# Will this change to a Trainium2 kernel pass its check?

The kernel runs 3 model parts in a row (switch, bloom560, glmedge) on the 8 cores of one Trainium2 chip. It is written with Tile and Bass and kept as a source tree under src/, which a build step joins into one file. The check builds it, runs it in the instruction-level simulator with the race detector on, and compares the outputs with a reference. The source before the change passes.

## The change

~~~diff
--- a/src/bloom560/sections.py
+++ b/src/bloom560/sections.py
@@ -86,7 +86,9 @@
         mlp.pick_rows(k, 0)
         gelu = mlp.up(k, 1)
         nc.scalar.preload_act_table_set(LN_EXP)
-        sums = glm_front.sum_rows(k, mlp.rows_down(k, mlp.pick_rows(k, 1, gelu)), lambda: mlp.down(k, 1, 0, range(4), gelu, start=True))
+        picked = mlp.pick_rows(k, 1, gelu)
+        mlp.down(k, 1, 0, range(2), gelu, start=True)
+        sums = glm_front.sum_rows(k, mlp.rows_down(k, picked), lambda: mlp.down(k, 1, 0, range(2, 4), gelu))
         finished(k, k.act, "ps", "hid2", "cols", "part2", "pq3")
         finished(k, k.dve, "pq3")
         up.multiply(range(2))
--- a/src/common/exchange.py
+++ b/src/common/exchange.py
@@ -14,6 +14,7 @@
 class Relay:
     def __init__(self, k, cc):
         self.k, self.cc, self.sems, self.leaving, self.moved = k, cc, list(cc.sems), [], []
+        self.sent, self.gone = self.take(2)
     def take(self, n):
         taken, self.sems = self.sems[:n], self.sems[n:]
         return taken
@@ -26,36 +27,40 @@
             for (out, in_), sem in zip(pairs, sems):
                 cc.wait_inc(sem, engines(back, in_).bit_count(), acquire=[out])
     def send(self, out, in_, **pattern):
-        local, sem = self.take(2)
-        self.cc.wait_inc(sem, self.cc.remote_dma_broadcast_einops(out, in_, remote_sem=sem, local_sem=local, **pattern), acquire=[out])
-        self.leaving.append((local, in_))
+        (sem,) = self.take(1)
+        self.cc.wait_inc(sem, self.cc.remote_dma_broadcast_einops(out, in_, remote_sem=sem, local_sem=self.sent, **pattern), acquire=[out])
+        self.leaving.append(in_)
     def settle(self):
-        for local, in_ in self.leaving:
-            self.cc.wait_inc(local, self.k.nc.gpsimd.remote_dma_broadcast_local_sem_inc, acquire_for_writing=[in_], block_collective=True)
+        if self.leaving:
+            inc = self.k.nc.gpsimd.remote_dma_broadcast_local_sem_inc * len(self.leaving)
+            self.cc.wait_inc(self.sent, inc, acquire_for_writing=self.leaving, block_collective=True)
         self.leaving = []
     def move(self, moves):
-        cc, sems, local = self.cc, self.take(len(moves)), self.take(len(moves))
+        n, cc = len(moves), self.cc
+        sems = self.take(min(n, 2))
         for arm in self.k.tc.SwitchCoreId([mybir.EngineType.Pool], n=128):
             rank = arm.logical % 8
             info = lambda of, r: get_cc_xor_peer_info(of, r, node_id_4=arm.node_id_4)
-            for i, (part, every, place) in enumerate(moves):
-                if rank:
-                    peer = info(arm.logical, rank)
-                    cc.remote_dma(place(rank), part, remote_sem=sems[i], local_sem=local[i], pid=peer.peer_pid, routing_id=peer.peer_routing_id, dma_engine_mask=engines(peer, part, i, len(moves)))
-                else:
-                    cc.wait_inc(sems[i], sum(engines(info(arm.logical ^ r, r), part, i, len(moves)).bit_count() for r in range(1, 8)), acquire=[every])
-        self.moved += [(sem, part, i, len(moves)) for i, ((part, _, _), sem) in enumerate(zip(moves, local))]
+            total = lambda i: sum(engines(info(arm.logical ^ r, r), moves[i][0], i, n).bit_count() for r in range(1, 8))
+            for i, (part, _, place) in enumerate(moves if rank else ()):
+                peer = info(arm.logical, rank)
+                cc.remote_dma(place(rank), part, remote_sem=sems[-(i == n - 1)], local_sem=self.gone, pid=peer.peer_pid, routing_id=peer.peer_routing_id, dma_engine_mask=engines(peer, part, i, n))
+            for sem, which in zip(sems, (range(n - 1), [n - 1])[-len(sems) :] if not rank else ()):
+                cc.wait_inc(sem, sum(map(total, which)), acquire=[moves[i][1] for i in which])
+        self.moved += [(part, i, n) for i, (part, _, _) in enumerate(moves)]
     def end(self):
         self.settle()
         for arm in self.k.tc.SwitchCoreId([mybir.EngineType.Pool], n=128) if self.moved else ():
             rank = arm.logical % 8
-            for sem, part, i, of in self.moved if rank else ():
-                mask = engines(get_cc_xor_peer_info(arm.logical, rank, node_id_4=arm.node_id_4), part, i, of)
-                self.cc.wait_inc(sem, mask.bit_count(), acquire_for_writing=[part])
+            if rank:
+                peer = get_cc_xor_peer_info(arm.logical, rank, node_id_4=arm.node_id_4)
+                left = sum(engines(peer, part, i, n).bit_count() for part, i, n in self.moved)
+                self.cc.wait_inc(self.gone, left, acquire_for_writing=[part for part, _, _ in self.moved])
 @contextmanager
-def relay(k, outs, moves, sends):
-    outs = outs + [every for _, every, _ in moves]
-    with k.tc.collective(replica_groups=CORES, shared_outs=outs, sems=len(outs) + sends + len(moves), stream="swap") as cc:
+def relay(k, outs, moves):
+    sems = len(outs) + sum(min(len(call), 2) for call in moves) + 2
+    outs = outs + [every for call in moves for _, every, _ in call]
+    with k.tc.collective(replica_groups=CORES, shared_outs=outs, sems=sems, stream="swap") as cc:
         to = Relay(k, cc)
         yield to
         to.end()
--- a/src/glmedge/config.py
+++ b/src/glmedge/config.py
@@ -1,5 +1,5 @@
 D, R, F = 2048, 1024, 768
 KT, FT = R // 128, F // 128
 EPS = 1e-6
-PIECES = (slice(0, 512), slice(512, 1024), slice(1024, 1536), slice(1536, 1792), slice(1792, 2048))
+PIECES = (slice(0, 512), slice(512, 1024), slice(1024, 1536), slice(1536, 2048))
 
--- a/src/glmedge/mlp.py
+++ b/src/glmedge/mlp.py
@@ -3,7 +3,7 @@
 from src.common.kernel import ACTF, ALU
 from src.common.order import finished
 from src.glmedge.config import FT, KT, PIECES
-BANKS = (2, 7, 3, 4, 5)
+BANKS = (2, 7, 3, 4)
 class Fold:
     def __init__(self, k, w):
         self.k, self.w, self.ticks = k, w, {}
--- a/src/glmedge/sections.py
+++ b/src/glmedge/sections.py
@@ -10,9 +10,9 @@
         act="ps gate3 x4 zeros",
         dve="ps gate3 hid3",
     ):
-        touch(k, act="y2_1 y2_3", dve="y2_0 y2_2 y2_4", spare=None)
+        touch(k, act="y2_1 y2_3", dve="y2_0 y2_2", spare=None)
         finished(k, k.act, "y2_1", "y2_3")
-        finished(k, k.dve, "y2_0", "y2_2", "y2_4")
+        finished(k, k.dve, "y2_0", "y2_2")
         k.nc.scalar.preload_act_table_set("silu_and_others")
         turned = mlp.turn(k)
         bloom_mlp.down(k, 0, 1, range(10, FT))
@@ -20,13 +20,13 @@
         finished(k, k.pe, "hid2", "pr_1", "wd2_2", "wd2_3")
         mlp.down(k, mlp.gate_up(k, turned))
 def finish(k):
-    with section(k, "glm_sum", pe="ps same16 parts3_0 parts3_1 parts3_2 parts3_3 parts3_4 pick3 y1b_0 y1b_1", act="ps zeros", dve="ps"):
+    with section(k, "glm_sum", pe="ps same16 parts3_0 parts3_1 parts3_2 parts3_3 pick3 y1b_0 y1b_1", act="ps zeros", dve="ps"):
         touch(k, spare=6)
         for n in range(2):
             mlp.residual(k, n)
             mlp.add_up(k, n)
-        for n in range(2, 5):
+        for n in range(2, 4):
             mlp.residual(k, n)
-        for n in range(2, 5):
+        for n in range(2, 4):
             mlp.add_up(k, n)
 
--- a/src/schedule.py
+++ b/src/schedule.py
@@ -26,7 +26,7 @@
         exchange(k, [(a.got2[:], a.mix2[:])], rearrange=HEADS)
         bloom.project(k)
         outs = [a.h3p[:], a.prq3[0:32, :], a.pr_0[:], a.x4n[:], a.pr_1[:]]
-        with relay(k, outs, y0.moves(), sends=1) as to:
+        with relay(k, outs, [y0.moves()]) as to:
             to.swap([(a.h3p[:], a.h3t[:])])
             to.move(y0.moves())
             bloom.neighbour(k)
@@ -39,7 +39,7 @@
         bloom.feed(k)
         on_rank0(k, y0.store)
         parts = [(getattr(a, f"parts3_{n}")[:], getattr(a, f"part3_{n}")[:]) for n in range(len(glm_mlp.PIECES))]
-        with relay(k, [out for out, _ in parts], y1.moves(0) + y1.moves(1) + y2.moves(), sends=len(parts)) as to:
+        with relay(k, [out for out, _ in parts], [y1.moves(0), y1.moves(1), y2.moves()]) as to:
             to.move(y1.moves(0))
             on_rank0(k, lambda: y1.store(0))
             glm.feed(k)
~~~

## Review

The diff changes Relay semaphores in src/common/exchange.py, merges the last two PIECES, and splits an mlp.down call in src/bloom560/sections.py. What do the current Relay and engines in src/common/exchange.py look like?

~~~text
$ cat -n src/common/exchange.py | sed -n '1,80p'
1	from contextlib import contextmanager
2	from concourse import mybir
3	from concourse.replica_groups import get_cc_xor_peer_info
4	from src.common.arena import BF
5	from src.common.kernel import CORES
6	def exchange(k, parts, **pattern):
7	    sent = k.nc.gpsimd.remote_dma_broadcast_local_sem_inc * len(parts)
8	    with k.tc.collective(replica_groups=CORES, shared_outs=[out for out, _ in parts], sems=len(parts) + 1) as cc:
9	        local, sems = cc.sems[0], cc.sems[1:]
10	        for (out, in_), sem in zip(parts, sems):
11	            inc = cc.remote_dma_broadcast_einops(out, in_, remote_sem=sem, local_sem=local, **pattern)
12	            cc.wait_inc(sem, inc, acquire=[out])
13	        cc.wait_inc(local, sent, acquire_for_writing=[in_ for _, in_ in parts], block_collective=True)
14	class Relay:
15	    def __init__(self, k, cc):
16	        self.k, self.cc, self.sems, self.leaving, self.moved = k, cc, list(cc.sems), [], []
17	    def take(self, n):
18	        taken, self.sems = self.sems[:n], self.sems[n:]
19	        return taken
20	    def swap(self, pairs):
21	        cc, sems = self.cc, self.take(len(pairs))
22	        for arm in self.k.tc.SwitchCoreId([mybir.EngineType.Pool], n=128):
23	            peer, back = (get_cc_xor_peer_info(x, 1, node_id_4=arm.node_id_4) for x in (arm.logical, arm.logical ^ 1))
24	            for (out, in_), sem in zip(pairs, sems):
25	                cc.remote_dma(out, in_, remote_sem=sem, pid=peer.peer_pid, routing_id=peer.peer_routing_id, dma_engine_mask=engines(peer, in_))
26	            for (out, in_), sem in zip(pairs, sems):
27	                cc.wait_inc(sem, engines(back, in_).bit_count(), acquire=[out])
28	    def send(self, out, in_, **pattern):
29	        local, sem = self.take(2)
30	        self.cc.wait_inc(sem, self.cc.remote_dma_broadcast_einops(out, in_, remote_sem=sem, local_sem=local, **pattern), acquire=[out])
31	        self.leaving.append((local, in_))
32	    def settle(self):
33	        for local, in_ in self.leaving:
34	            self.cc.wait_inc(local, self.k.nc.gpsimd.remote_dma_broadcast_local_sem_inc, acquire_for_writing=[in_], block_collective=True)
35	        self.leaving = []
36	    def move(self, moves):
37	        cc, sems, local = self.cc, self.take(len(moves)), self.take(len(moves))
38	        for arm in self.k.tc.SwitchCoreId([mybir.EngineType.Pool], n=128):
39	            rank = arm.logical % 8
40	            info = lambda of, r: get_cc_xor_peer_info(of, r, node_id_4=arm.node_id_4)
41	            for i, (part, every, place) in enumerate(moves):
42	                if rank:
43	                    peer = info(arm.logical, rank)
44	                    cc.remote_dma(place(rank), part, remote_sem=sems[i], local_sem=local[i], pid=peer.peer_pid, routing_id=peer.peer_routing_id, dma_engine_mask=engines(peer, part, i, len(moves)))
45	                else:
46	                    cc.wait_inc(sems[i], sum(engines(info(arm.logical ^ r, r), part, i, len(moves)).bit_count() for r in range(1, 8)), acquire=[every])
47	        self.moved += [(sem, part, i, len(moves)) for i, ((part, _, _), sem) in enumerate(zip(moves, local))]
48	    def end(self):
49	        self.settle()
50	        for arm in self.k.tc.SwitchCoreId([mybir.EngineType.Pool], n=128) if self.moved else ():
51	            rank = arm.logical % 8
52	            for sem, part, i, of in self.moved if rank else ():
53	                mask = engines(get_cc_xor_peer_info(arm.logical, rank, node_id_4=arm.node_id_4), part, i, of)
54	                self.cc.wait_inc(sem, mask.bit_count(), acquire_for_writing=[part])
55	@contextmanager
56	def relay(k, outs, moves, sends):
57	    outs = outs + [every for _, every, _ in moves]
58	    with k.tc.collective(replica_groups=CORES, shared_outs=outs, sems=len(outs) + sends + len(moves), stream="swap") as cc:
59	        to = Relay(k, cc)
60	        yield to
61	        to.end()
62	def on_rank0(k, work, *engines):
63	    for arm in k.tc.SwitchCoreId([mybir.EngineType.SP, *engines], n=128):
64	        if arm.logical % 8 == 0:
65	            work()
66	def engines(peer, part, i=0, of=1):
67	    bits = [1 << b for b in range(16) if peer.peer_dma_mask >> b & 1]
68	    n = max(1, min(part.shape[0] // 4, len(bits)))
69	    if n < len(bits):
70	        n = min(n, len(bits) // min(of, 4))
71	    first = n * i % len(bits)
72	    return sum(bits[first : first + n])
73	class Rows:
74	    def __init__(self, k, tiles, out):
75	        rows, at, self.k, self.parts = out[:, :].rearrange("(b r j) f -> b r j f", b=4, r=8), 0, k, []
76	        for tile in tiles:
77	            n = tile.shape[1]
78	            self.parts.append((tile, k.nc.dram_tensor(f"{tile.name}_all", [4, 8, 32, n], BF), rows[:, :, :, at : at + n]))
79	            at += n
80	    def own(self):
~~~

The diff alone does not show the schedule. In what order does src/schedule.py run the relays, moves, sends and stores?

~~~text
$ cat -n src/schedule.py | sed -n '1,80p'
1	from concourse import mybir
2	from src.bloom560 import sections as bloom
3	from src.common.exchange import Blocks, Rows, exchange, on_rank0, relay
4	from src.glmedge import mlp as glm_mlp
5	from src.glmedge import sections as glm
6	from src.switch import sections as switch
7	from src.switch.fallback import fallback, read_flag
8	HEADS, ROWS = "R p S t -> S p R t", "R (S j) a f -> S (R j) a f"
9	def run(k):
10	    a = k.a
11	    y0, y1 = Rows(k, [a.y0b], k.outs[0]), Rows(k, [a.y1b_0, a.y1b_1], k.outs[1])
12	    y2 = Blocks(k, glm_mlp.pieces(k), a.y2all, k.outs[2])
13	    with k.tc.manual_schedule():
14	        switch.attend(k)
15	        exchange(k, [(a.got1a[0:64], a.mix1a[0:64]), (a.got1b[64:128], a.mix1b[64:128])], rearrange=HEADS)
16	        switch.dispatch(k)
17	        exchange(k, [(a.sent_in[:], a.sent[:])], rearrange=ROWS, sizes=dict(j=16))
18	        switch.expert(k)
19	        exchange(k, [(a.back_in[:], a.back[:])], rearrange=ROWS, sizes=dict(j=16))
20	        fallback(k, read_flag(k))
21	        bloom.begin(k)
22	        quarters = enumerate((a.zall2_0, a.zall2_1, a.zall2_2, a.zall2_3))
23	        exchange(k, [(out[:].rearrange("p r k t -> p r (k t)"), a.z2t[:, b, :, :].rearrange("p k t -> p (k t)")) for b, out in quarters], repeat="R p f -> S p R f")
24	        bloom.attend(k)
25	        y0.own()
26	        exchange(k, [(a.got2[:], a.mix2[:])], rearrange=HEADS)
27	        bloom.project(k)
28	        outs = [a.h3p[:], a.prq3[0:32, :], a.pr_0[:], a.x4n[:], a.pr_1[:]]
29	        with relay(k, outs, y0.moves(), sends=1) as to:
30	            to.swap([(a.h3p[:], a.h3t[:])])
31	            to.move(y0.moves())
32	            bloom.neighbour(k)
33	            to.swap([(a.prq3[0:32, :], a.pq3[32:64, :])])
34	            to.swap([(a.pr_0[:], a.pp_0[:])])
35	            bloom.rows(k)
36	            to.send(a.x4n[:], a.z4[1:32:2, :], repeat="R j f -> S (R j) f")
37	            to.settle()
38	            to.swap([(a.pr_1[:], a.pp_1[:])])
39	        bloom.feed(k)
40	        on_rank0(k, y0.store)
41	        parts = [(getattr(a, f"parts3_{n}")[:], getattr(a, f"part3_{n}")[:]) for n in range(len(glm_mlp.PIECES))]
42	        with relay(k, [out for out, _ in parts], y1.moves(0) + y1.moves(1) + y2.moves(), sends=len(parts)) as to:
43	            to.move(y1.moves(0))
44	            on_rank0(k, lambda: y1.store(0))
45	            glm.feed(k)
46	            to.move(y1.moves(1))
47	            on_rank0(k, lambda: (y1.store(1), y1.own()))
48	            for part in parts:
49	                to.send(*part, rearrange="R (S j) f -> S (R j) f", sizes=dict(j=16))
50	            glm.finish(k)
51	            y2.own()
52	            to.move(y2.moves())
53	        on_rank0(k, y2.store, mybir.EngineType.Activation)
~~~

The diff alone does not show how BANKS and PIECES are used. Which PSUM banks and tiles does src/glmedge/mlp.py take per piece?

~~~text
$ cat -n src/glmedge/mlp.py | sed -n '1,80p'
1	from src.common.arena import BF
2	from src.common.columns import eight
3	from src.common.kernel import ACTF, ALU
4	from src.common.order import finished
5	from src.glmedge.config import FT, KT, PIECES
6	BANKS = (2, 7, 3, 4, 5)
7	class Fold:
8	    def __init__(self, k, w):
9	        self.k, self.w, self.ticks = k, w, {}
10	    def multiply(self, tiles=range(KT), on_dve=False):
11	        k, s, v, w = self.k, self.k.nc.scalar, self.k.nc.vector, self.w
12	        for t in tiles:
13	            x, g = w[:, 0, t, :], eight(k.a, "glmedge_g_m", t)
14	            self.ticks[t] = (k.dve, k.dve(v.tensor_scalar_mul(x, x, g))) if on_dve else (k.act, k.act(s.activation(x, x, ACTF.Copy, scale=g)))
15	    def add(self, tiles=range(KT), done=0):
16	        k, v, w = self.k, self.k.nc.vector, self.w
17	        for t in tiles:
18	            if t >= done:
19	                counter, tick = self.ticks[t]
20	                counter.wait(v, tick)
21	            last = v.scalar_tensor_tensor(w[:, 0, t, :], w[:, 1, t, :], eight(k.a, "glmedge_g_m", t, 1), w[:, 0, t, :], op0=ALU.mult, op1=ALU.add)
22	        k.dve(last)
23	def turn(k):
24	    nc, a, act = k.nc, k.a, k.act
25	    ticks = []
26	    for half, bank in enumerate((5, 6)):
27	        out = a.bank(bank, dtype=BF)[:, 0:512]
28	        for t in range(4):
29	            last = nc.tensor.transpose(out[:, 128 * t : 128 * t + 128], a.x4n[:, 4 * half + t :: KT], a.ident[:])
30	        k.pe.wait(nc.scalar, k.pe(last))
31	        ticks.append(act(nc.scalar.copy(a.x4[:, 4 * half : 4 * half + 4, :], out.rearrange("p (k r) -> p k r", k=4))))
32	    return ticks
33	def gate_up(k, turned):
34	    nc, a, pe, v, s, dve, act = k.nc, k.a, k.pe, k.nc.vector, k.nc.scalar, k.dve, k.act
35	    hid = a.hid3[:].rearrange("p m t -> p (m t)")
36	    ticks = []
37	    for i, w in enumerate((a.w3g, a.w3u)):
38	        for first, n in ((0, 4), (4, 2)):
39	            for m in range(first, first + n):
40	                out = a.bank(3 + 2 * i + first // 4)[:, 128 * (m % 4) : 128 * (m % 4) + 128]
41	                for t in range(KT):
42	                    act.wait(nc.tensor, turned[i or t // 4])
43	                    last = nc.tensor.matmul(out, w[:, 0, t, m::FT], a.x4[:, t, :], start=t == 0, stop=t == KT - 1)
44	            tick = pe(last)
45	            pe.wait(v if i else s, tick)
46	            lo, hi = 128 * first, 128 * (first + n)
47	            if i == 0:
48	                gate = act(s.activation(a.gate3[:, lo:hi], a.bank(3 + first // 4)[:, 0 : hi - lo], ACTF.Silu))
49	            else:
50	                act.wait(v, gate)
51	                ticks.append(dve(v.tensor_tensor(hid[:, lo:hi], a.gate3[:, lo:hi], a.bank(5 + first // 4)[:, 0 : hi - lo], op=ALU.mult)))
52	    return ticks
53	def down(k, hid):
54	    nc, a, pe = k.nc, k.a, k.pe
55	    for n, cols in enumerate(PIECES):
56	        out = a.bank(BANKS[n])[:, 0 : cols.stop - cols.start]
57	        for m in range(FT):
58	            k.dve.wait(nc.tensor, hid[m // 4])
59	            last = nc.tensor.matmul(out, a.hid3[:, m, :], a.wd3[:, m, cols], start=m == 0, stop=m == FT - 1)
60	        eng, c, copy = (nc.scalar, k.act, nc.scalar.copy) if n % 2 else (nc.vector, k.dve, nc.vector.tensor_copy)
61	        pe.wait(eng, pe(last))
62	        c(copy(getattr(a, f"part3_{n}")[:], out), by=2)
63	        finished(k, c, f"part3_{n}", before=1)
64	def rows(n):
65	    return slice(32 * (n // 2), 32 * (n // 2) + 16)
66	def pieces(k):
67	    return [(getattr(k.a, f"y2_{n}")[rows(n), :], cols) for n, cols in enumerate(PIECES)]
68	def total(k, n):
69	    return k.a.bank(n % 2)[rows(n), 0 : PIECES[n].stop - PIECES[n].start]
70	def residual(k, n):
71	    cols, y1b = slice(PIECES[n].start % 1024, (PIECES[n].stop - 1) % 1024 + 1), (k.a.y1b_0, k.a.y1b_1)
72	    k.nc.tensor.matmul(total(k, n), k.a.pick3[0:32, :], y1b[cols.start // 512][0:32, cols.start % 512 : (cols.stop - 1) % 512 + 1], start=True, stop=False)
73	def add_up(k, n):
74	    nc, a = k.nc, k.a
75	    tick = k.pe(nc.tensor.matmul(total(k, n), a.same16[:], getattr(a, f"parts3_{n}")[:], start=False, stop=True))
76	    eng, c, copy = (nc.scalar, k.act, nc.scalar.copy) if n % 2 else (nc.vector, k.dve, nc.vector.tensor_copy)
77	    k.pe.wait(eng, tick)
78	    c(copy(getattr(a, f"y2_{n}")[rows(n), :], total(k, n)), by=2)
79	    finished(k, c, f"y2_{n}", before=1)
~~~

src/common/exchange.py lines 6 to 72 showed the old separate local semaphores; src/schedule.py lines 29 to 52 showed both relays; src/glmedge/mlp.py line 6 and line 56 showed the banks. Hazards: counts on the shared sent and gone semaphores, grouped remote waits, memory of the widened piece 3, and banks of the earlier down call. What do Rows and Blocks put into moves?

~~~text
$ cat -n src/common/exchange.py | sed -n '73,150p'
73	class Rows:
74	    def __init__(self, k, tiles, out):
75	        rows, at, self.k, self.parts = out[:, :].rearrange("(b r j) f -> b r j f", b=4, r=8), 0, k, []
76	        for tile in tiles:
77	            n = tile.shape[1]
78	            self.parts.append((tile, k.nc.dram_tensor(f"{tile.name}_all", [4, 8, 32, n], BF), rows[:, :, :, at : at + n]))
79	            at += n
80	    def own(self):
81	        for tile, _, rows in self.parts:
82	            self.k.nc.sync.dma_start(out=rows[:, 0, :, :], in_=tile[:])
83	    def moves(self, i=0):
84	        tile, every, _ = self.parts[i]
85	        return [(tile[:], every[:, :, :, :], lambda rank: every[:, rank, :, :])]
86	    def store(self, i=0):
87	        _, every, rows = self.parts[i]
88	        pieces = lambda rows: rows.rearrange("r j f -> r (j f)").rearrange("r (c e) -> c r e", e=2048)
89	        sync = self.k.nc.sync
90	        if len(self.parts) > 1:
91	            out, in_ = (x.rearrange("b r j f -> (r j) b f") for x in (rows[:, 1:, :, :], every[:, 1:, :, :]))
92	            sync.dma_start(out=out, in_=in_)
93	            return
94	        for b in range(4):
95	            sync.dma_start(out=pieces(rows[b, 1:, :, :]), in_=pieces(every[b, 1:, :, :]))
96	class Blocks:
97	    def __init__(self, k, pieces, every, out):
98	        self.k, self.pieces, self.every, self.out = k, pieces, every, out
99	    def own(self):
100	        for piece, cols in self.pieces:
101	            self.k.nc.sync.dma_start(out=self.out[0:16, cols], in_=piece)
102	    def moves(self):
103	        place = lambda cols: lambda rank: self.every[16 * rank : 16 * rank + 16, cols]
104	        return [(piece, self.every[:, cols], place(cols)) for piece, cols in self.pieces]
105	    def store(self):
106	        last = self.pieces[-1][1]
107	        for cols in (slice(0, last.start), last):
108	            self.k.nc.scalar.dma_start(out=self.out[16:, cols], in_=self.every[16:, cols])
~~~

src/glmedge/mlp.py lines 53 to 79 showed its uses of PIECES, and the bloom side is unread. What stands around the split down call in src/bloom560/sections.py?

~~~text
$ cat -n src/bloom560/sections.py | sed -n '40,119p'
40	        warm(k, 3, 6)
41	        rest(k, "z2t")
42	        load.load_up(k, (3,))
43	        load.load_row_biases(k)
44	        load.load_down(k, range(4))
45	        glm_load.load_gate(k, range(EARLIER))
46	        attention.attention(k)
47	EARLIER = 1
48	def project(k):
49	    nc = k.nc
50	    with section(
51	        k, "bloom_outproj",
52	        pe="ps zeros ones brow2 ident y0b got2 wo2 z3 hid2 wu2_0 wu2_1 wu2_2 wu2_3 wd2_0 wd2_1",
53	        act="ps zeros mv2 shift2 z3 colv hid2 cols",
54	        dve="ps st2 mv2 shift2 z3 colv x3r",
55	    ):
56	        touch(k, pe="wo2 wu2_0 wu2_1 wu2_2 wu2_3 wd2_0 wd2_1", act="hid2", dve="z3 h3t x3r")
57	        rest(k, "mix2")
58	        glm_load.load_gate(k, range(EARLIER, 8))
59	        outproj.begin(k)
60	        warm(k, 2, 4)
61	        ticks = outproj.project(k)
62	        ready = outproj.norm(k, ticks)
63	        finished(k, k.act, "h3t")
64	        finished(k, k.dve, "h3t")
65	        for lo, _ in outproj.HALVES:
66	            biased = outproj.row_bias(k, 1, lo)
67	        kept = glm_front.keep_rows(k, k.pe(biased))
68	        gelu = mlp.up(k, 0, ready)
69	        k.act.wait(nc.sync, gelu[0])
70	        glm_load.load_up(k)
71	        glm_load.load_down(k)
72	        k.dve.wait(nc.tensor, kept)
73	        mlp.down(k, 0, 0, range(EARLY), gelu)
74	EARLY = 6
75	def neighbour(k):
76	    nc, v = k.nc, k.nc.vector
77	    with section(
78	        k, "bloom_neighbour",
79	        pe="ps h3p hid2 hr2 wu2_0 wu2_1 wu2_2 wu2_3 wd2_0 wd2_1 wd2_2 wd2_3",
80	        act="colv w3u",
81	        dve="ps colv w3g",
82	    ):
83	        gate, up = glm_mlp.Fold(k, k.a.w3g), glm_mlp.Fold(k, k.a.w3u)
84	        gate.multiply(on_dve=True)
85	        gate.add()
86	        mlp.pick_rows(k, 0)
87	        gelu = mlp.up(k, 1)
88	        nc.scalar.preload_act_table_set(LN_EXP)
89	        sums = glm_front.sum_rows(k, mlp.rows_down(k, mlp.pick_rows(k, 1, gelu)), lambda: mlp.down(k, 1, 0, range(4), gelu, start=True))
90	        finished(k, k.act, "ps", "hid2", "cols", "part2", "pq3")
91	        finished(k, k.dve, "pq3")
92	        up.multiply(range(2))
93	        glm_front.add_kept(k, sums)
94	        finished(k, k.dve, "part2", "x3r", "hid2", "hr2")
95	        mlp.round_partial(k, 0, mlp.down(k, 1, 0, range(4, FT), stop=True))
96	        mlp.down(k, 1, 1, range(3), start=True)
97	def rows(k):
98	    with section(
99	        k, "bloom_rows",
100	        pe="ps hid2 wd2_0 wd2_1 wd2_2 wd2_3",
101	        act="zeros colv w3u r3 gate3 y1r",
102	        dve="colv w3u x3r prq3 y1r r3",
103	    ):
104	        up = glm_mlp.Fold(k, k.a.w3u)
105	        glm_front.normalize(k)
106	        finished(k, k.dve, "z4")
107	        up.multiply(range(2, 8))
108	        mlp.round_partial(k, 1, mlp.down(k, 1, 1, range(3, FT), stop=True))
109	        finished(k, k.dve, "ps")
110	        up.add(range(2), done=2)
111	        mlp.down(k, 0, 0, range(EARLY, FT))
112	def feed(k):
113	    with section(
114	        k, "bloom_mlp",
115	        pe="ps ident hid2 pr_0 wd2_0 wd2_1 wd2_2",
116	        dve="w3u colv",
117	    ):
118	        rest(k, "z4")
119	        mlp.round_own(k, 0, mlp.add_partial(k, 0))
~~~

src/glmedge/mlp.py lines 62 and 78 build names such as part3_ and y2_ from the piece number. Where in src/ are those tiles, PIECES and the y2 and parts3 names placed or named?

~~~text
$ grep -rnE 'PIECES|part3|parts3|y2_|y2all|y1b|BANKS' src
src/bloom560/mlp.py:6:BANKS = ((None, 2, 7, 3), (4, 5, 6, 3))
src/bloom560/mlp.py:10:    for g, number in enumerate(BANKS[side]):
src/bloom560/mlp.py:58:    k.dve(k.nc.vector.tensor_copy((k.a.y1b_0, k.a.y1b_1)[half][:], k.a.ps[:, lo:hi]), by=2)
src/bloom560/mlp.py:59:    finished(k, k.dve, f"y1b_{half}", before=1)
src/bloom560/plan.py:18:    **stack(A0 + 38_944, ("y1b_0", [512], BF), ("y1b_1", [512], BF), ("brow2", [2, 1024], BF), end=A0 + 45_088),
src/schedule.py:11:    y0, y1 = Rows(k, [a.y0b], k.outs[0]), Rows(k, [a.y1b_0, a.y1b_1], k.outs[1])
src/schedule.py:12:    y2 = Blocks(k, glm_mlp.pieces(k), a.y2all, k.outs[2])
src/schedule.py:41:        parts = [(getattr(a, f"parts3_{n}")[:], getattr(a, f"part3_{n}")[:]) for n in range(len(glm_mlp.PIECES))]
src/glmedge/config.py:4:PIECES = (slice(0, 512), slice(512, 1024), slice(1024, 1536), slice(1536, 1792), slice(1792, 2048))
src/glmedge/sections.py:13:        touch(k, act="y2_1 y2_3", dve="y2_0 y2_2 y2_4", spare=None)
src/glmedge/sections.py:14:        finished(k, k.act, "y2_1", "y2_3")
src/glmedge/sections.py:15:        finished(k, k.dve, "y2_0", "y2_2", "y2_4")
src/glmedge/sections.py:23:    with section(k, "glm_sum", pe="ps same16 parts3_0 parts3_1 parts3_2 parts3_3 parts3_4 pick3 y1b_0 y1b_1", act="ps zeros", dve="ps"):
src/glmedge/mlp.py:5:from src.glmedge.config import FT, KT, PIECES
src/glmedge/mlp.py:6:BANKS = (2, 7, 3, 4, 5)
src/glmedge/mlp.py:55:    for n, cols in enumerate(PIECES):
src/glmedge/mlp.py:56:        out = a.bank(BANKS[n])[:, 0 : cols.stop - cols.start]
src/glmedge/mlp.py:62:        c(copy(getattr(a, f"part3_{n}")[:], out), by=2)
src/glmedge/mlp.py:63:        finished(k, c, f"part3_{n}", before=1)
src/glmedge/mlp.py:67:    return [(getattr(k.a, f"y2_{n}")[rows(n), :], cols) for n, cols in enumerate(PIECES)]
src/glmedge/mlp.py:69:    return k.a.bank(n % 2)[rows(n), 0 : PIECES[n].stop - PIECES[n].start]
src/glmedge/mlp.py:71:    cols, y1b = slice(PIECES[n].start % 1024, (PIECES[n].stop - 1) % 1024 + 1), (k.a.y1b_0, k.a.y1b_1)
src/glmedge/mlp.py:72:    k.nc.tensor.matmul(total(k, n), k.a.pick3[0:32, :], y1b[cols.start // 512][0:32, cols.start % 512 : (cols.stop - 1) % 512 + 1], start=True, stop=False)
src/glmedge/mlp.py:75:    tick = k.pe(nc.tensor.matmul(total(k, n), a.same16[:], getattr(a, f"parts3_{n}")[:], start=False, stop=True))
src/glmedge/mlp.py:78:    c(copy(getattr(a, f"y2_{n}")[rows(n), :], total(k, n)), by=2)
src/glmedge/mlp.py:79:    finished(k, c, f"y2_{n}", before=1)
src/glmedge/plan.py:2:from src.glmedge.config import PIECES
src/glmedge/plan.py:6:    **stack(A0 + 22_016, *((f"part3_{n}", [p.stop - p.start], BF) for n, p in enumerate(PIECES))),
src/glmedge/plan.py:7:    **stack(WU2 + 16_384, *((f"parts3_{n}", [p.stop - p.start], BF) for n, p in enumerate(PIECES)), end=WU2 + 24_576),
src/glmedge/plan.py:11:    **stack(WU2 + 24_576, ("y2all", [2048], BF), *((f"y2_{n}", [p.stop - p.start], BF) for n, p in enumerate(PIECES))),
~~~

The grep showed BANKS in src/bloom560/mlp.py, and neighbour is at src/bloom560/sections.py line 75. Which banks, starts and waits do the split down call and rows_down use?

~~~text
$ cat -n src/bloom560/mlp.py | sed -n '1,66p'
1	from src.bloom560.config import FT, KT
2	from src.bloom560.outproj import HALVES
3	from src.common.columns import turned
4	from src.common.kernel import ACTF
5	from src.common.order import finished
6	BANKS = ((None, 2, 7, 3), (4, 5, 6, 3))
7	def up(k, side, ready=None):
8	    nc, a, pe, act, s = k.nc, k.a, k.pe, k.act, k.nc.scalar
9	    x, ticks = (a.h3t, a.h3p)[side], []
10	    for g, number in enumerate(BANKS[side]):
11	        first = number is None
12	        out = [a.bank(3 + m)[:, 0:128] if first else a.bank(number)[:, 128 * m : 128 * m + 128] for m in range(4)]
13	        if (side, g) == (0, 3):
14	            act.wait(nc.tensor, ticks[0])
15	        steps = [(m, t) for m in range(4) for t in range(KT)]
16	        for m, t in sorted(steps, key=lambda step: step[1]) if first else steps:
17	            if first:
18	                ready[t][0].wait(nc.tensor, ready[t][1])
19	            w = getattr(a, f"wu2_{t // 2}")
20	            last = nc.tensor.matmul(out[m], w[:, t % 2, 512 * g + m : 512 * g + 512 : 4], x[:, t, :], start=t == 0, stop=t == KT - 1)
21	        pe.wait(s, pe(last))
22	        for m in range(4):
23	            last = s.activation(a.hid2[:, FT * side + 4 * g + m, :], out[m], ACTF.Gelu_apprx_tanh, bias=turned(a, "bloom560_b_up", 4 * m + g))
24	        ticks.append(act(last))
25	    return ticks
26	def down(k, side, half, tiles, ticks=None, start=False, stop=False):
27	    nc, a, (lo, hi) = k.nc, k.a, HALVES[half]
28	    out = a.bank((2, 7)[half]) if side else a.ps[:, lo:hi]
29	    for m in tiles:
30	        if ticks:
31	            k.act.wait(nc.tensor, ticks[m // 4])
32	        w = getattr(a, f"wd2_{m // 4}")
33	        last = nc.tensor.matmul(out, a.hid2[:, FT * side + m, :], w[:, m % 4, lo:hi], start=start and m == 0, stop=stop and m == FT - 1, skip_group_check=not side)
34	    return k.pe(last)
35	def pick_rows(k, side, ticks=None):
36	    v, a, picked, cols = k.nc.vector, k.a, [], slice(16 * side, 16 * side + 16)
37	    for i, tick in enumerate(ticks or [0]):
38	        n = 4 if ticks else FT
39	        k.act.wait(v, tick)
40	        picked.append(k.dve(v.tensor_copy(a.hr2[:, n * i : n * i + n, cols], a.hid2[:, FT * side + n * i : FT * side + n * i + n, 1:32:2])))
41	    return picked
42	def rows_down(k, picked):
43	    nc, a, done = k.nc, k.a, []
44	    for half, (lo, hi) in enumerate(HALVES):
45	        for m in range(FT):
46	            k.dve.wait(nc.tensor, picked[m // 4])
47	            out, w = a.bank(4 + half)[32 * (m % 4) : 32 * (m % 4) + 32, :], getattr(a, f"wd2_{m // 4}")
48	            last = nc.tensor.matmul(out, a.hr2[:, m, :], w[:, m % 4, lo:hi], start=m < 4, stop=m >= FT - 4)
49	        done.append(k.pe(last))
50	    return done
51	def round_partial(k, half, tick):
52	    k.pe.wait(k.nc.vector, tick)
53	    k.dve(k.nc.vector.tensor_copy((k.a.pp_0, k.a.pp_1)[half][:], k.a.bank((2, 7)[half])), by=2)
54	    finished(k, k.dve, f"pp_{half}", before=1)
55	def round_own(k, half, tick):
56	    lo, hi = HALVES[half]
57	    k.pe.wait(k.nc.vector, tick)
58	    k.dve(k.nc.vector.tensor_copy((k.a.y1b_0, k.a.y1b_1)[half][:], k.a.ps[:, lo:hi]), by=2)
59	    finished(k, k.dve, f"y1b_{half}", before=1)
60	def add_partial(k, half):
61	    lo, hi = HALVES[half]
62	    return k.pe(k.nc.tensor.matmul(k.a.ps[:, lo:hi], k.a.ident[:], (k.a.pr_0, k.a.pr_1)[half][:], start=False, stop=True, skip_group_check=True))
~~~

neighbour takes sum_rows from glm_front. Which files and lines define it and the helpers section, finished, rest, touch, stack and bank?

~~~text
$ grep -rnE 'def (sum_rows|keep_rows|add_kept|section|finished|rest|touch|stack|bank|warm|wait|__call__)\b|glm_front' src
src/bloom560/sections.py:8:from src.glmedge import front as glm_front
src/bloom560/sections.py:37:        glm_front.constants(k)
src/bloom560/sections.py:67:        kept = glm_front.keep_rows(k, k.pe(biased))
src/bloom560/sections.py:89:        sums = glm_front.sum_rows(k, mlp.rows_down(k, mlp.pick_rows(k, 1, gelu)), lambda: mlp.down(k, 1, 0, range(4), gelu, start=True))
src/bloom560/sections.py:93:        glm_front.add_kept(k, sums)
src/bloom560/sections.py:105:        glm_front.normalize(k)
src/switch/front.py:15:    def wait(self, engine, *key):
src/common/warm.py:2:def warm(k, bank, n):
src/common/warm.py:6:def touch(k, pe="", act="", dve="", bank=7, spare=6):
src/common/arena.py:31:    def bank(self, b, n=1, dtype=F32):
src/common/arena.py:34:def stack(base, *items, end=BYTES):
src/common/stream.py:28:def rest(k, name):
src/common/order.py:6:    def __call__(self, ins, by=1):
src/common/order.py:10:    def wait(self, engine, tick):
src/common/order.py:16:def finished(k, counter, *names, before=0):
src/common/order.py:19:def section(k, name, **uses):
src/common/softmax.py:20:    def wait(self, engine, *key):
src/glmedge/front.py:17:def keep_rows(k, tick):
src/glmedge/front.py:23:def sum_rows(k, parts, between):
src/glmedge/front.py:39:def add_kept(k, ticks):
~~~

The grep pointed to src/glmedge/front.py lines 17 to 39 for keep_rows, sum_rows and add_kept; src/bloom560/mlp.py line 28 puts side 1 half 0 in bank 2 and line 33 starts it at m 0. Does anything in front.py read or write bank 2 near that start?

~~~text
$ cat -n src/glmedge/front.py | sed -n '1,70p'
1	from src.common.kernel import ACTF, ALU
2	from src.common.norm import mean_square
3	from src.common.order import finished
4	from src.common.warm import touch
5	from src.bloom560.outproj import HALVES
6	from src.glmedge.config import EPS, R
7	def constants(k):
8	    a, g, pool = k.a, k.nc.gpsimd, k.pool
9	    ramp = lambda out, step, base: pool(g.affine_select(out=out, in_=out, pattern=[[step, 16]], compare_op=ALU.not_equal, fill=1.0, base=base, channel_multiplier=1))
10	    g.memset(a.pick3[:], 0.0)
11	    pool.wait(g, pool(g.memset(a.sum3[:], 0.0)))
12	    ramp(a.pick3[:], -2, -1)
13	    for q in range(4):
14	        for side in range(2):
15	            last = ramp(a.sum3[:, 32 * side + 1 : 32 * side + 32 : 2], -1, -32 * q - 16 * side)
16	        pool.wait(g, last)
17	def keep_rows(k, tick):
18	    v, a = k.nc.vector, k.a
19	    k.pe.wait(v, tick)
20	    for lo, hi in HALVES:
21	        last = v.tensor_copy(a.x3r[0:32, lo:hi], a.ps[0:32, lo:hi])
22	    return k.dve(last)
23	def sum_rows(k, parts, between):
24	    nc, a, pe, v, s = k.nc, k.a, k.pe, k.nc.vector, k.nc.scalar
25	    engines = ((v, k.dve, v.tensor_copy), (s, k.act, s.copy))
26	    copied, ticks = [], []
27	    for half, (eng, c, copy) in enumerate(engines):
28	        pe.wait(eng, parts[half])
29	        copied.append((c, c(copy(a.part2[:, 512 * half : 512 * half + 512], a.bank(4 + half)))))
30	    between()
31	    for half, (c, tick) in enumerate(copied):
32	        c.wait(nc.tensor, tick)
33	        ticks.append(pe(nc.tensor.matmul(a.bank((6, 3)[half])[0:64, :], a.sum3[:], a.part2[:, 512 * half : 512 * half + 512], start=True, stop=True)))
34	    finished(k, pe, "part2", "sum3")
35	    for half, (eng, c, copy) in enumerate(engines[::-1]):
36	        pe.wait(eng, ticks[half])
37	        c(copy(a.pq3[32:64, 512 * half : 512 * half + 512], a.bank((6, 3)[half])[32:64, :]))
38	    return ticks
39	def add_kept(k, ticks):
40	    v, a = k.nc.vector, k.a
41	    for half, (lo, hi) in enumerate(HALVES):
42	        k.pe.wait(v, ticks[half])
43	        k.dve(v.tensor_tensor(a.x3r[0:32, lo:hi], a.bank((6, 3)[half])[0:32, :], a.x3r[0:32, lo:hi], op=ALU.add))
44	def normalize(k):
45	    nc, a, v, s, dve, act = k.nc, k.a, k.nc.vector, k.nc.scalar, k.dve, k.act
46	    touch(k, act="gate3 r3", dve="y1r z4", spare=None)
47	    for i, (lo, hi) in enumerate(HALVES):
48	        dve.wait(s, dve(v.tensor_tensor(a.y1r[0:32, lo:hi], a.x3r[0:32, lo:hi], a.prq3[0:32, lo:hi], op=ALU.add)))
49	        squared = act(mean_square(nc, s, a.gate3[0:32, 0:512], a.y1r[0:32, lo:hi], R, a.r3[0:32, i : i + 1]))
50	        act.wait(s, squared)
51	        if i == 0:
52	            first = squared
53	    act.wait(v, first)
54	    dve.wait(s, dve(v.tensor_scalar(a.r3[0:32, 0:1], a.r3[0:32, 0:1], EPS, None, op0=ALU.add)))
55	    act.wait(s, act(s.activation(a.r3[0:32, 1:2], a.r3[0:32, 1:2], ACTF.Ln, bias=a.r3[0:32, 0:1])))
56	    act.wait(v, act(s.activation(a.r3[0:32, 0:1], a.r3[0:32, 1:2], ACTF.Exp, scale=-0.5)))
57	    return dve(v.tensor_scalar_mul(a.z4[0:32, :], a.y1r[0:32, :], a.r3[0:32, 0:1]))
~~~

src/common/exchange.py line 12 and line 34 call wait_inc and its semaphore rules are unread. Where in the library is wait_inc, remote_dma and the collective context defined?

~~~text
$ grep -rnE 'def wait_inc|class TileCollectiveContext|def remote_dma|def collective\(' lib/concourse
(library or docs, not printed)
~~~

src/glmedge/front.py lines 29 and 33 use banks 4, 5, 6 and 3. The grep pointed to tile.py line 603 for the collective class. What are its semaphore rules?

~~~text
$ cat -n lib/concourse/tile.py | sed -n '603,682p'
(library or docs, not printed)
~~~

The grep pointed to tile.py line 727 for wait_inc. Does it permit different totals per arm?

~~~text
$ cat -n lib/concourse/tile.py | sed -n '727,806p'
(library or docs, not printed)
~~~

Lines 653 to 654 of tile.py bar further sends on a local slot after a wait_inc on it that Pool does not execute; lines 756 to 760 allow different totals per arm. The changed kernel now goes to the check: does it pass?

## Verdict

1. The change puts Relay's broadcast completions on sent and all move completions on gone, groups the arrivals of a move, merges pieces 3 and 4, and starts bank 2 before rows_down.
2. Old Relay used one local slot per send. tile.py lines 653 to 654 bar a send on such a slot after a wait_inc on it that Pool does not execute. src/schedule.py sends x4n once, then settles; the second relay settles in end. The one wait on gone sums its masks in end. Closed.
3. A grouped slot is met by the whole sum for its moves only; sems[-1] serves the last piece. The last relay takes 4 + 4 + 2 = 10 slots: 4 sends, 1 + 1 + 2 for moves, 2 local. Closed.
4. The piece stacks keep 2048 columns, so parts3 still takes 4096 bytes from WU2 + 16_384. Piece 3 reads y1b_1 columns 0 to 511. Closed.
5. Piece 3 fills bank 4. gate_up's ACT read precedes hid[0], since DVE waits for gate, and down waits for hid[0]. Closed.
6. Bank 2: in neighbour, up side 1 uses 4, 5, 6, 3; rows_down 4, 5; sum_rows 4, 5, 6, 3. Start stays at m 0, and m 2 and 3 wait for gelu. The earlier reader is ACT in project; the entry wait across sections was not read, so it stays open, but the old code likely relies on it too.
7. The shared counts weigh most, and they come out exact.

Forecast: passes.

## The check

~~~text
tile_stack_switch_bloom560_glmedge.py: 40 modules, 1957 lines
Relative error of output 0 in the simulator: 4.141e-03
Relative error of output 1 in the simulator: 6.897e-03
Relative error of output 2 in the simulator: 7.866e-03
1 passed
~~~

## What the pass rests on

The check passed with relative errors 4.141e-03, 6.897e-03 and 7.866e-03. The grouped arrival count in Relay.move carries pieces 0 to 2 of y2 on one slot. What does the check report if that count covers the arrivals of the last piece of each group alone?

In Relay.move of src/common/exchange.py, rank 0 waits on the first slot for the sum of the increments of pieces 0, 1 and 2 before y2.store reads columns 0 to 1535 of y2all. The patch counts one piece of the group. Groups of one piece keep their count. The increments of any of the three pieces can then meet the smaller count, so the store may read y2all before the others have arrived. The race detector should name a semaphore race on that slot.

~~~diff
--- a/src/common/exchange.py
+++ b/src/common/exchange.py
@@ -46,7 +46,7 @@
                 peer = info(arm.logical, rank)
                 cc.remote_dma(place(rank), part, remote_sem=sems[-(i == n - 1)], local_sem=self.gone, pid=peer.peer_pid, routing_id=peer.peer_routing_id, dma_engine_mask=engines(peer, part, i, n))
             for sem, which in zip(sems, (range(n - 1), [n - 1])[-len(sems) :] if not rank else ()):
-                cc.wait_inc(sem, sum(map(total, which)), acquire=[moves[i][1] for i in which])
+                cc.wait_inc(sem, total(which[-1]), acquire=[moves[i][1] for i in which])
         self.moved += [(part, i, n) for i, (part, _, _) in enumerate(moves)]
     def end(self):
         self.settle()
~~~

Semaphore race: the build should succeed, and the run should stop with SemaphoreRace on rank 0, at a wait for the first y2 slot that increments of pieces 0, 1 and 2 can all meet.

~~~text
tile_stack_switch_bloom560_glmedge.py: 40 modules, 1957 lines
E   concourse.bass_interp.WorkerRaceCondition: Worker process crashed during simulation: 1 (exit code 1)
E   Worker 1 raised bass_rust.SemaphoreRace: Activation (I-14636) waits for semaphore $122 collective_4_88 >= 68, which can be met by core 2 (I-5050) (incremented it to 52), core 3 (I-5054) (incremented it to 56), core 5 (I-5040) (incremented it to 58), core 7 (I-5032) (incremented it to 60), core 4 (I-5036) (incremented it to 62), core 2 (I-5051) (incremented it to 66), core 4 (I-5037) (incremented it to 68) and also by core 5 (I-5042) (incremented it to 90), core 6 (I-5028) (incremented it to 92), core 6 (I-5029) (incremented it to 94), core 1 (I-5047) (incremented it to 98), core 6 (I-5030) (incremented it to 100), core 1 (I-5048) (incremented it to 104), core 2 (I-5052) (incremented it to 108): on hardware the wait may pass after either.
1 failed
~~~

## Why

In Relay.move of src/common/exchange.py, the y2 pieces 0, 1 and 2 share one arrival slot, and rank 0 announces the sum of their increments with all three column ranges of y2all in acquire. With that sum the kernel passed. With total(which[-1]) in its place, worker 1 raised SemaphoreRace: the Activation wait for collective_4_88 >= 68 could be met by different increments, and the listed ones went on to 108. The runs do not isolate the shared sent and gone slots, the merged piece in bank 4 or the earlier start in bank 2. In the source before the change and in the version that passed, each arrival wait in Relay.move counted every increment of the pieces it covered; the version that counted one piece of three failed.

Read before the verdict: src/common/exchange.py:1-80, src/schedule.py:1-80, src/glmedge/mlp.py:1-80, src/common/exchange.py:73-150, src/bloom560/sections.py:40-119, src/bloom560/mlp.py:1-66, src/glmedge/front.py:1-70, lib/concourse/tile.py:603-682, lib/concourse/tile.py:727-806.
